# Will this change to a Trainium2 kernel pass its check?

The kernel runs 3 model parts in a row (fastc, vitl, phimoe) on the 8 cores of one Trainium2 chip. It is written with Tile and Bass and kept as a source tree under src/, which a build step joins into one file. The check builds it, runs it in the instruction-level simulator with the race detector on, and compares the outputs with a reference. The source before the change passes.

## The change

~~~diff
--- a/src/common/consts.py
+++ b/src/common/consts.py
@@ -8,20 +8,20 @@
         self.pick = at("pick", [128, 4, WIDE], BF16)
         self.half = at("half", [128, 8], F32)
         self.tops = at("tops", [128, 4, 128], BF16)
-    def make(self, m):
+    def make(self, m, done):
         g, pool = m.nc.gpsimd, m.pool
         pool.wait(pool.did(g.memset(self.ident[:, :], 0.0)))
         first = pool.did(g.affine_select(out=self.ident[:, :], in_=self.ident[:, :], compare_op=ALU.not_equal, fill=1.0, base=0,
                                          pattern=[[-1, 128]], channel_multiplier=1))
-        pool.did(g.memset(self.half[:, :], -0.5))
-        pool.did(g.memset(self.tops[:, :, :], 0.0))
+        done.at(first, self.ident)
+        done.at(pool.did(g.memset(self.half[:, :], -0.5)), self.half)
         pool.wait(pool.did(g.memset(self.pick[:, :, :], 0.0)))
-        pool.did(g.affine_select(out=self.pick[:, :, :], in_=self.pick[:, :, :], compare_op=ALU.not_equal, fill=1.0, base=0,
-                                 pattern=[[-32, 4], [0, WIDE]], channel_multiplier=1))
+        done.at(pool.did(g.affine_select(out=self.pick[:, :, :], in_=self.pick[:, :, :], compare_op=ALU.not_equal, fill=1.0, base=0,
+                                         pattern=[[-32, 4], [0, WIDE]], channel_multiplier=1)), self.pick)
         pool.wait(first)
-        pool.did(g.tensor_scalar(self.minus[:, :], self.ident[:, :], -1.0, None, ALU.mult))
-    def all(self):
-        return [self.ident, self.minus, self.pick, self.half, self.tops]
+        done.at(pool.did(g.tensor_scalar(self.minus[:, :], self.ident[:, :], -1.0, None, ALU.mult)), self.minus, self.ident)
+    def make_rest(self, m, done):
+        done.at(m.pool.did(m.nc.gpsimd.memset(self.tops[:, :, :], 0.0)), self.tops)
 def add_row(m, out, rows, j, n, first=True, last=False):
     return m.nc.tensor.matmul(out, lhsT=m.const.pick[:, j, 0:n], rhs=rows, start=first, stop=last)
 
--- a/src/fastc/start.py
+++ b/src/fastc/start.py
@@ -47,20 +47,21 @@
         load_first(m, f, done)
         load_rest(m, f, done, stream)
     with section(m, "constants") as done:
-        f.norm.clear(m)
-        m.const.make(m)
-        for t in (*(x[:, :] for x in f.norm.xn), f.mix_got[:, :, :]):
-            m.pool.did(nc.gpsimd.memset(t, 0.0))
-        done.pool = [*m.const.all(), f.norm.mv, f.mix_got]
+        cleared = f.norm.clear(m)
+        m.const.make(m, done)
         for x in f.norm.xn:
-            done.at(m.pool.now(), x)
+            done.at(pool.did(nc.gpsimd.memset(x[:, :], 0.0)), x)
+        m.const.make_rest(m, done)
+        done.at(pool.did(nc.gpsimd.memset(f.mix_got[:, :, :], 0.0)), f.mix_got)
+        done.at(cleared, f.norm.mv)
     with section(m, "first_norm") as done:
-        keep_warm(m, 11)
+        act.did(nc.scalar.activation(out=f.rinv[:, 0:1], in_=m.const.half[0:ROWS, 0:1], func=ACT.Silu))
+        done.at(f.early.turn(m, 5), f.early.cols, m.arena.pairs[2])
+        keep_warm(m, 8)
         pe.did(nc.tensor.matmul(m.arena.bank(0)[:, 0:128], lhsT=m.const.ident[:, :], rhs=m.const.ident[:, :], start=True, stop=True))
-        act.did(nc.scalar.activation(out=f.rinv[:, 0:1], in_=m.const.half[0:ROWS, 0:1], func=ACT.Silu))
         for g, t in enumerate(f.norm.norm_both(m, [lambda g=g: (f.xin[:, g, :], None) for g in range(GROUPS)], EPS)):
             done.at(t, f.norm.xn[g])
-        done.pe = [m.const.ident, m.const.pick, m.arena.pairs[0]]
+        done.pe = [f.early.rows, m.const.ident, m.const.pick, m.arena.pairs[0], m.arena.pairs[2]]
         done.act = [m.const.half, f.rinv]
         done.dve = [f.xin, *f.norm.own()]
         done.pool = [m.const.half, f.norm.mv, f.norm.rstd]
@@ -68,12 +69,11 @@
     def __init__(self, m, f):
         self.m, self.f = m, f
     def before(self):
-        m, f = self.m, self.f
-        ticks = [c.turn(m, bank, scaled) for c, bank, scaled in ((f.early, 5, ()), (f.taps, 4, (("taps", 0, 36, 0.5),)))]
-        m.act.wait(ticks[0])
-        m.dve.wait(ticks[1])
+        pass
     def emit(self):
         m, f, nc, dve = self.m, self.f, self.m.nc, self.m.dve
+        self.taps = f.taps.turn(m, 4, (("taps", 0, 36, 0.5),))
+        dve.wait(self.taps)
         for k in range(4):
             for j in range(TAPS):
                 dve.did(nc.vector.tensor_scalar(f.diag[:, k, j, :], m.const.ident[:, :], f.taps("taps", 4 * j + k), None, ALU.mult))
@@ -87,6 +87,7 @@
         self.made = dve.now()
     def later(self, tick):
         m, f, nc, act = self.m, self.f, self.m.nc, self.m.act
+        m.pe.wait(self.taps)
         for j in range(2):
             for g in range(2):
                 self.trig = act.did(nc.scalar.copy(out=f.trig[:, j, g, :, :], in_=f.angles[:, j, g, :].unsqueeze(1).to_broadcast([80, 4, 32])))
@@ -108,7 +109,7 @@
         act.did(nc.scalar.copy(out=f.trigT[:, :, :].rearrange("p j t -> p (j t)"), in_=m.arena.bank16(1)[:, 0 : 2 * OWN]))
     def last(self, done):
         f, m = self.f, self.m
-        done.pe += [f.early.rows, f.taps.rows, f.late.rows, f.trig]
+        done.pe += [f.taps.rows, f.late.rows, f.trig]
         done.at(self.wqk, f.wqk, f.wq, f.wk)
         done.act += [f.trig, f.angles, f.late.cols, f.trigT, m.arena.pairs[0]]
         done.at(self.made, f.diag, f.taps.cols, m.const.ident, m.const.minus, f.rot, f.qT, f.kT, f.V)
--- a/src/schedule.py
+++ b/src/schedule.py
@@ -24,7 +24,7 @@
 from src.vitl.state import Vitl
 def fastc(m, f, v, h, stream):
     start(m, f, stream)
-    ffn(m, f, f.xin, "f1", f.f1up, f.f1down, Meanwhile(m, f), then_norm(m, f, EPS), 3)
+    ffn(m, f, f.xin, "f1", f.f1up, f.f1down, Meanwhile(m, f), then_norm(m, f, EPS), 5)
     with opened(m, [f.qT[0:64, :], f.kT[0:64, :]], 2) as cc:
         queries_keys(m, f)
         cc.send(*to_heads(f))
~~~

## Review

The change moves constant set-up, the early turn and the taps turn in src/fastc/start.py. What do lines 1 to 80 of src/fastc/start.py look like before the change: which sections, waits and ticks do they hold?

~~~text
$ cat -n src/fastc/start.py | sed -n '1,80p'
1	from src.common.engines import section
2	from src.common.names import ACT, ALU
3	from src.common.stream import hold
4	from src.common.warm import keep_warm
5	from src.fastc.config import EPS, GROUPS, HALO, OWN, ROWS, TAPS
6	def load_first(m, f, done):
7	    nc, x, edge = m.nc, m.ins["fastc_x"], m.tc.alloc_semaphore("in_edges")
8	    in_x = m.tc.alloc_semaphore("in_x")
9	    q, pid, p = nc.sync, m.pid, nc.scalar.partition_id()
10	    for queue, out, first, n in ((q, f.xin[HALO:ROWS, 0, :], pid * OWN, 80), (nc.scalar, f.xin[0:80, 1, :], p * OWN + 80, 80),
11	                                 (q, f.xin[0:HALO, 0, :], ((pid + 7) & 7) * OWN + (OWN - HALO), HALO), (nc.scalar, f.xin[80:ROWS, 1, :], ((p + 1) & 7) * OWN, HALO)):
12	        queue.dma_start(out=out, in_=x[m.ds(first, n), :]).then_inc(in_x, 16)
13	    f.early.load(m, done, nc.scalar)
14	    f.taps.load(m, done, nc.scalar)
15	    table = nc.inline_tensor(m.np.array([[r > 0, r < 7] for r in range(8)], dtype="float32"), name="fc_edges")
16	    q.dma_start(out=f.mask[:, :], in_=table[m.ds(pid, 1), :].to_broadcast([128, 2])).then_inc(edge, 16)
17	    done.more.update({(in_x, 64): [f.xin], (edge, 16): [f.mask]})
18	def load_rest(m, f, done, stream):
19	    q, i = m.nc.sync, m.ins
20	    in_rows, in_angles = (m.tc.alloc_semaphore("in_" + k) for k in ("rows", "angles"))
21	    stream.emit(done, 0, 1)
22	    for k in f.row_at:
23	        m.nc.scalar.dma_start(out=f.row_in(k), in_=i["fastc_" + k][0:512].unsqueeze(0)).then_inc(in_rows, 16)
24	    r = f.late.n - 8
25	    f.late.load(m, done, q, [(f.late.rows[r : r + 8, 64 * c : 64 * c + 64], i["fastc_b_" + k].rearrange("(h e) -> h e", e=64)) for c, k in enumerate("qk")])
26	    for j, k in enumerate(("fastc_cos", "fastc_sin")):
27	        q.dma_start(out=f.angles[:, j, :, :], in_=i[k].rearrange("(g p) n -> p g n", p=80)).then_inc(in_angles, 16)
28	    stream.emit(done, 2, 3)
29	    done.more.update({(in_rows, 16 * len(f.row_at)): [f.rows], (in_angles, 32): [f.angles]})
30	def load_small(m, f, v, h):
31	    with section(m, "load_small") as done:
32	        hold(m, (f.mix_got,))
33	        in_out, q = m.tc.alloc_semaphore("in_out_rows"), m.nc.sync
34	        for k, t in f.bc.items():
35	            q.dma_start(out=t[:, :], in_=m.ins["fastc_" + k].unsqueeze(0).to_broadcast([ROWS, 512])).then_inc(in_out, 16)
36	        done.more[(in_out, 32)] = [*f.bc.values(), f.mix_got]
37	        v.load(m, done)
38	        h.load(m, done)
39	def start(m, f, stream):
40	    nc, pe, act, pool = m.nc, m.pe, m.act, m.pool
41	    with section(m, "zeros") as done:
42	        for t in (f.early.rows[:, :], f.late.rows[:, :], f.rows[:, :, :]):
43	            m.dve.did(nc.vector.memset(t, 0.0))
44	        done.at((m.dve, 1), f.early.rows)
45	        done.dve = [f.rows, f.late.rows]
46	    with section(m, "first_loads") as done:
47	        load_first(m, f, done)
48	        load_rest(m, f, done, stream)
49	    with section(m, "constants") as done:
50	        f.norm.clear(m)
51	        m.const.make(m)
52	        for t in (*(x[:, :] for x in f.norm.xn), f.mix_got[:, :, :]):
53	            m.pool.did(nc.gpsimd.memset(t, 0.0))
54	        done.pool = [*m.const.all(), f.norm.mv, f.mix_got]
55	        for x in f.norm.xn:
56	            done.at(m.pool.now(), x)
57	    with section(m, "first_norm") as done:
58	        keep_warm(m, 11)
59	        pe.did(nc.tensor.matmul(m.arena.bank(0)[:, 0:128], lhsT=m.const.ident[:, :], rhs=m.const.ident[:, :], start=True, stop=True))
60	        act.did(nc.scalar.activation(out=f.rinv[:, 0:1], in_=m.const.half[0:ROWS, 0:1], func=ACT.Silu))
61	        for g, t in enumerate(f.norm.norm_both(m, [lambda g=g: (f.xin[:, g, :], None) for g in range(GROUPS)], EPS)):
62	            done.at(t, f.norm.xn[g])
63	        done.pe = [m.const.ident, m.const.pick, m.arena.pairs[0]]
64	        done.act = [m.const.half, f.rinv]
65	        done.dve = [f.xin, *f.norm.own()]
66	        done.pool = [m.const.half, f.norm.mv, f.norm.rstd]
67	class Meanwhile:
68	    def __init__(self, m, f):
69	        self.m, self.f = m, f
70	    def before(self):
71	        m, f = self.m, self.f
72	        ticks = [c.turn(m, bank, scaled) for c, bank, scaled in ((f.early, 5, ()), (f.taps, 4, (("taps", 0, 36, 0.5),)))]
73	        m.act.wait(ticks[0])
74	        m.dve.wait(ticks[1])
75	    def emit(self):
76	        m, f, nc, dve = self.m, self.f, self.m.nc, self.m.dve
77	        for k in range(4):
78	            for j in range(TAPS):
79	                dve.did(nc.vector.tensor_scalar(f.diag[:, k, j, :], m.const.ident[:, :], f.taps("taps", 4 * j + k), None, ALU.mult))
80	        zero = [dve.did(nc.vector.memset(t, 0.0)) for t in (f.rot[:, :], f.qT[:, :], f.kT[:, :])][-1]
~~~

Lines 1 to 80 show the sections and that before() used to wait act on the early tick and dve on the taps tick; section is imported from src/common/engines.py. How does a section collect its releases, and what do did, wait and at do exactly?

~~~text
$ cat -n src/common/engines.py | sed -n '1,60p'
1	from contextlib import contextmanager
2	class Line:
3	    def __init__(self, sem, engine):
4	        self.engine, self.sem, self.n, self.seen = engine, sem, 0, {}
5	    def did(self, ins):
6	        ins.then_inc(self.sem, 1)
7	        self.n += 1
8	        return self, self.n
9	    def wait(self, *ticks):
10	        for tick in ticks:
11	            if tick is None:
12	                continue
13	            line, n = tick
14	            if self.seen.get(line, 0) < n:
15	                self.engine.wait_ge(line.sem, n)
16	                self.seen[line] = n
17	    def now(self):
18	        return self, self.n
19	class Done:
20	    def __init__(self):
21	        self.pe, self.act, self.dve, self.pool, self.more = [], [], [], [], {}
22	    def at(self, tick, *tensors):
23	        line, n = tick
24	        self.more.setdefault((line.sem, n), []).extend(tensors)
25	@contextmanager
26	def section(m, name):
27	    lines = {"pe": m.pe, "act": m.act, "dve": m.dve, "pool": m.pool}
28	    for line in lines.values():
29	        line.n, line.seen = 0, {}
30	    done, table = Done(), {}
31	    with m.tc.tile_critical(name=name, done=table):
32	        yield done
33	        for key, line in lines.items():
34	            tensors = getattr(done, key)
35	            assert line.n > 0 or not tensors, (name, key)
36	            if line.n:
37	                table.setdefault((line.sem, line.n), []).extend(whole(t) for t in tensors)
38	        for key, tensors in done.more.items():
39	            table.setdefault(key, []).extend(whole(t) for t in tensors)
40	def whole(t):
41	    return t[(slice(None),) * len(t.shape)]
42	class Banks:
43	    def __init__(self, m, banks):
44	        self.m, self.banks, self.turn, self.free = m, banks, 0, {}
45	    def take(self):
46	        b = self.banks[self.turn % len(self.banks)]
47	        self.turn += 1
48	        self.m.pe.wait(self.free.get(b))
49	        return b
50	    def give(self, b, tick):
51	        self.free[b] = tick
~~~

The engines file showed that every section resets its counts and hands a table of (semaphore, count) to tensors to tile_critical. Where are clear, turn, norm_both and the tensors early, taps and rinv defined in src/, and who else calls turn, const.all and const.make?

~~~text
$ grep -rnE 'def clear|def turn|def norm_both|\.turn\(|\.early|\.taps|rinv|const\.all|const\.make|def all' src
src/vitl/project.py:8:def turn_bias(m, v):
src/vitl/state.py:17:        self.rinv = at("vl_rinv", [128, 4], F32)
src/vitl/fold.py:7:        self.v.cols.turn(self.m, 5, line=self.m.act)
src/vitl/enter.py:35:        act.did(nc.scalar.activation(out=v.rinv[:, 0:1], in_=m.const.half[:, 0:1], func=ACT.Exp))
src/vitl/enter.py:40:        done.act = [v.rinv, m.const.half, v.kT, v.bias, m.arena.pairs[1]]
src/vitl/attend.py:26:        a = Attention(m, 0.125, *items(m, v), v.rinv, m.const.tops)
src/vitl/attend.py:29:        m.act.did(m.nc.scalar.activation(out=v.rinv[:, 3:4], in_=m.const.half[:, 0:1], func=ACT.Silu))
src/vitl/attend.py:31:        done.act = [v.rinv, m.const.half]
src/vitl/attend.py:34:        done.dve = [m.const.tops, v.rinv, v.mix_send, m.arena.pairs[3]]
src/common/consts.py:23:    def all(self):
src/common/columns.py:19:    def turn(self, m, bank, scaled=(), line=None):
src/common/memory.py:25:    "fc_rinv": (60896, "start", "attend"),
src/common/memory.py:76:    "vl_rinv": (209536, "enter", "vattend"),
src/common/attention.py:5:    def __init__(self, m, scale, maxes, rows, exps, mixes, rinv, tops):
src/common/attention.py:6:        self.m, self.scale, self.rinv, self.tops, self.read = m, scale, rinv, tops, {}
src/common/attention.py:67:            rinv = self.rinv[0:rows, 0:groups].unsqueeze(2)
src/common/attention.py:69:            dve.wait(dve.did(nc.vector.reciprocal(rinv, got[:, :, 64:65])))
src/common/attention.py:70:            self.norm = dve.did(nc.vector.tensor_tensor(out=send, in0=got[:, :, 0:64], in1=rinv.to_broadcast([rows, groups, 64]), op=ALU.mult))
src/common/norms.py:11:    def clear(self, m):
src/common/norms.py:30:    def norm_both(self, m, made, eps):
src/phimoe/prepare.py:16:        dve.wait(h.cols.turn(m, 5))
src/fastc/start.py:13:    f.early.load(m, done, nc.scalar)
src/fastc/start.py:14:    f.taps.load(m, done, nc.scalar)
src/fastc/start.py:42:        for t in (f.early.rows[:, :], f.late.rows[:, :], f.rows[:, :, :]):
src/fastc/start.py:44:        done.at((m.dve, 1), f.early.rows)
src/fastc/start.py:51:        m.const.make(m)
src/fastc/start.py:54:        done.pool = [*m.const.all(), f.norm.mv, f.mix_got]
src/fastc/start.py:60:        act.did(nc.scalar.activation(out=f.rinv[:, 0:1], in_=m.const.half[0:ROWS, 0:1], func=ACT.Silu))
src/fastc/start.py:64:        done.act = [m.const.half, f.rinv]
src/fastc/start.py:72:        ticks = [c.turn(m, bank, scaled) for c, bank, scaled in ((f.early, 5, ()), (f.taps, 4, (("taps", 0, 36, 0.5),)))]
src/fastc/start.py:79:                dve.did(nc.vector.tensor_scalar(f.diag[:, k, j, :], m.const.ident[:, :], f.taps("taps", 4 * j + k), None, ALU.mult))
src/fastc/start.py:99:        act.wait(f.late.turn(m, 0, line=act))
src/fastc/start.py:111:        done.pe += [f.early.rows, f.taps.rows, f.late.rows, f.trig]
src/fastc/start.py:114:        done.at(self.made, f.diag, f.taps.cols, m.const.ident, m.const.minus, f.rot, f.qT, f.kT, f.V)
src/fastc/final.py:18:def turn_out(m, f, g):
src/fastc/state.py:12:        self.early = Columns(m, "fc_early", [(k, v(k)) for k in KEYS_EARLY])
src/fastc/state.py:14:        self.taps = Columns(m, "fc_taps", [("taps", v("taps").rearrange("j f -> (j f)"))])
src/fastc/state.py:41:        self.rinv = at("fc_rinv", [ROWS, 4], F32)
src/fastc/state.py:56:        return (self.early if key in KEYS_EARLY else self.late)(key, k)
src/fastc/conv.py:58:        def turned_mix(g):
(48 lines in all)
~~~

The grep placed turn in src/common/columns.py, clear and norm_both in src/common/norms.py, and the memory table in src/common/memory.py. Which engine does turn copy with, what does it wait for, and what does it return?

~~~text
$ cat -n src/common/columns.py | sed -n '1,50p'
1	from src.common.names import BF16, F32
2	class Columns:
3	    def __init__(self, m, name, vectors, spare=0):
4	        self.at, rows = {}, 0
5	        for key, v in vectors:
6	            self.at[key] = rows
7	            rows += v.shape[0] // 128
8	        rows += spare
9	        assert rows <= 128
10	        self.name, self.vectors, self.n = name, vectors, rows
11	        self.rows = m.arena.at(name + "_rows", [128, 128], BF16)
12	        self.cols = m.arena.at(name + "_cols", [128, rows], F32)
13	    def load(self, m, done, queue, more=()):
14	        moves = [(self.rows[self.at[k] : self.at[k] + v.shape[0] // 128, :], v.rearrange("(k p) -> k p", p=128)) for k, v in self.vectors]
15	        sem = m.tc.alloc_semaphore("in_" + self.name)
16	        for out, src in [*moves, *more]:
17	            queue.dma_start(out=out, in_=src).then_inc(sem, 16)
18	        done.more[(sem, 16 * (len(moves) + len(more)))] = [self.rows]
19	    def turn(self, m, bank, scaled=(), line=None):
20	        out = m.arena.bank16(bank)[:, 0 : self.n]
21	        t = m.pe.did(m.nc.tensor.transpose(out, self.rows[0 : self.n, :], m.const.ident[0 : self.n, 0 : self.n]))
22	        if line is m.act:
23	            m.act.wait(t)
24	            return m.act.did(m.nc.scalar.copy(out=self.cols[:, :], in_=out))
25	        m.dve.wait(t)
26	        t = m.dve.did(m.nc.vector.tensor_copy(out=self.cols[:, :], in_=out))
27	        for key, k, n, factor in scaled:
28	            m.dve.wait(t)
29	            c = self.cols[:, self.at[key] + k : self.at[key] + k + n]
30	            t = m.dve.did(m.nc.vector.tensor_scalar(c, c, factor, None, m.alu.mult))
31	        return t
32	    def __call__(self, key, k=0):
33	        c = self.at[key] + k
34	        return self.cols[:, c : c + 1]
~~~

The columns file showed turn copying with dve unless line is act and transposing with const.ident. What does clear in src/common/norms.py return, and which engines does norm_both use, with which waits?

~~~text
$ cat -n src/common/norms.py | sed -n '1,80p'
1	from src.common.names import ACT, ALU, BF16, F32
2	class Norm:
3	    def __init__(self, m, name, rows, groups, width, first=0):
4	        self.rows, self.groups, self.width, self.p = rows, groups, width, slice(first, first + rows)
5	        self.parts = max(1, width // 512)
6	        at = m.arena.at
7	        self.stats = at(name + "_stats", [128, groups, self.parts, 6], F32)
8	        self.mv = at(name + "_mv", [128, groups, 2], F32)
9	        self.rstd = at(name + "_rstd", [128, groups], F32)
10	        self.xn = [at(f"{name}_xn{g}", [128, width], BF16) for g in range(groups)]
11	    def clear(self, m):
12	        return m.pool.did(m.nc.gpsimd.memset(self.mv[:, :, :], 1.0))
13	    def part(self, m, g, c, x, ready):
14	        m.dve.wait(ready)
15	        self.last = m.dve.did(m.nc.vector.bn_stats(out=self.stats[self.p, g, c, :], in_=x))
16	    def measure(self, m, g, eps):
17	        nc, dve, pool, p = m.nc, m.dve, m.pool, self.p
18	        dve.wait(self.last)
19	        dve.wait(dve.did(nc.vector.bn_aggr(out=self.mv[p, g, :], in_=self.stats[p, g, :, :])))
20	        pool.wait(dve.did(nc.vector.tensor_scalar(self.mv[p, g, 1:2], self.mv[p, g, 1:2], eps, None, ALU.add)))
21	        return pool.did(nc.gpsimd.tensor_tensor(self.rstd[:, g : g + 1], self.mv[:, g, 1:2], m.const.half[:, 0:1], ALU.pow))
22	    def rows_of(self, g):
23	        return self.mv[self.p, g, 0:1], self.rstd[self.p, g : g + 1]
24	    def apply(self, m, g, x, eps, root=None):
25	        m.dve.wait(root or self.measure(m, g, eps))
26	        return m.dve.did(m.nc.vector.tensor_scalar(self.xn[g][self.p, :], x, *self.rows_of(g), ALU.subtract, ALU.mult))
27	    def norm(self, m, g, x, eps, ready):
28	        self.part(m, g, 0, x, ready)
29	        return self.apply(m, g, x, eps)
30	    def norm_both(self, m, made, eps):
31	        x0, t = made[0]()
32	        self.part(m, 0, 0, x0, t)
33	        root = self.measure(m, 0, eps)
34	        x1, t1 = made[1]()
35	        first = self.apply(m, 0, x0, eps, root)
36	        self.part(m, 1, 0, x1, t1)
37	        return [first, self.apply(m, 1, x1, eps)]
38	    def own(self):
39	        return [self.stats, self.mv, self.rstd]
40	def in_turn(tiles, alone=False):
41	    half = tiles // 2
42	    return list(range(tiles)) if alone else [k for j in range(half) for k in (half + j, j)]
43	class Turner:
44	    def __init__(self, m, done, home, rows, p=None):
45	        self.m, self.done, self.home, self.rows, self.p, self.free = m, done, home, rows, p or slice(0, 128), [None, None]
46	        self.pitch = self.p.stop - self.p.start
47	    def flip(self, src, tiles, xn=None):
48	        m, half, ticks = self.m, tiles // 2, []
49	        for i in range(2):
50	            m.pe.wait(xn, self.free[i])
51	            for j in range(half):
52	                to = m.arena.bank16(6 + i)[:, j * self.pitch : (j + 1) * self.pitch]
53	                t = m.nc.tensor.transpose(to, src(i * half + j), m.const.ident[self.p, self.p])
54	            ticks.append(m.pe.did(t))
55	        self.flipped = ticks
56	        return ticks
57	    def _bank(self, i, half):
58	        return self.m.arena.bank16(6 + i)[:, 0 : half * self.pitch].rearrange("p (k t) -> p k t", t=self.pitch)
59	    def plain(self, out, tiles, cols=None):
60	        m, half, ticks, cols = self.m, tiles // 2, [], cols or slice(0, self.rows)
61	        for i, line in enumerate((m.act, m.dve)):
62	            line.wait(self.flipped[i])
63	            src, dst = self._bank(i, half)[:, :, cols], out[:, i * half : (i + 1) * half, :]
64	            self.free[i] = line.did(m.nc.scalar.copy(out=dst, in_=src) if i == 0 else m.nc.vector.tensor_copy(out=dst, in_=src))
65	            ticks += [self.free[i]] * half
66	            self.done.at(self.free[i], m.arena.pairs[3], self.home)
67	        return ticks
68	    def scaled(self, out, tiles, gain, bias, func=ACT.Identity, alone=False):
69	        m, half, ticks = self.m, tiles // 2, []
70	        for i in range(2):
71	            by_act = i == 0 or alone or func != ACT.Identity
72	            line = m.act if by_act else m.dve
73	            line.wait(self.flipped[i])
74	            for j in range(half):
75	                k, src = i * half + j, self._bank(i, half)[:, j, 0 : self.rows]
76	                if by_act:
77	                    t = m.nc.scalar.activation(out=out[:, k, :], in_=src, func=func, scale=gain(k), bias=bias(k))
78	                else:
79	                    t = m.nc.vector.tensor_scalar(out[:, k, :], src, gain(k), bias(k), ALU.mult, ALU.add)
80	                ticks.append(line.did(t))
~~~

The norms file showed clear returning its tick. Which pages or lines under docs/ describe tile_critical, its done table and what its completion semaphores mean for later readers?

~~~text
$ grep -rnE 'tile_critical|done=' docs
(library or docs, not printed)
~~~

The grep pointed to docs/trainium-docs/programming-models/02-tile.md, lines 118 to 160. By those rules, what does an engine wait for at entry, and what does a second key for one tensor mean?

~~~text
$ cat -n docs/trainium-docs/programming-models/02-tile.md | sed -n '116,172p'
(library or docs, not printed)
~~~

The page showed that with done= Tile lets each instruction in a body start after previous accesses to its tensors as their dependences require, and has subsequent code wait for the listed value where it depends on how the body used a listed tile, several keys for one tile all needing to be reached, with order inside a body left to the kernel. Where does src/ define ffn and call before, emit, later, between, end and last?

~~~text
$ grep -rnE 'def ffn|then_norm|\.before\(|\.emit\(m|\.emit\(\)|\.later\(|\.between\(|\.end\(|\.last\(|bank\(4|bank\(5|Banks\(|pairs\[2\]' src
src/vitl/last.py:35:        own.end()
src/vitl/mlp.py:9:        self.done, self.banks, self.made, self.used = done, Banks(self.m, (0, 1, 2, 3)), {}, {}
src/vitl/mlp.py:51:        own.end()
src/vitl/project.py:19:    halves = [(m.arena.bank(4 + c), slice(512 * c, 512 * c + 512)) for c in range(2)]
src/vitl/project.py:32:    x = m.arena.pairs[2][:, :, :].rearrange("p b c -> p (b c)")
src/vitl/project.py:36:        done.at(pe.now(), v.mix_got, v.b_o, v.xr, v.mixT, v.wo, m.arena.pairs[2])
src/vitl/project.py:49:        done.dve = [v.mixT, v.cols.cols, v.xb, v.b_down, *s.own(), *s.xn, m.arena.pairs[2]]
src/vitl/fold.py:28:        done.act += [v.cols.cols, self.m.arena.pairs[2]]
src/vitl/enter.py:31:        emit([m.arena.bank(4)[:, 0:64], m.arena.bank(5)[:, 0:64]], 1, 1, 16, lambda t: t[:, 0:64].rearrange("p (r t) -> p r t", r=1))
src/vitl/enter.py:46:        banks = Banks(m, (6, 7, 0, 2))
src/vitl/enter.py:61:        done.act = [v.kT, v.V, v.bias, m.arena.pairs[1], m.arena.pairs[2]]
src/schedule.py:7:from src.fastc.ffn import ffn, then_norm
src/schedule.py:27:    ffn(m, f, f.xin, "f1", f.f1up, f.f1down, Meanwhile(m, f), then_norm(m, f, EPS), 3)
src/common/attention.py:9:        self.ring, self.norm = Banks(m, (4, 5, 6)), None
src/phimoe/leave.py:26:        own.end()
src/phimoe/prepare.py:21:        nc, pe, dve, ps = m.nc, m.pe, m.dve, m.arena.bank(4)[0:64, 0:OWN]
src/phimoe/prepare.py:44:        done.dve = [h.ones, h.cols.cols, h.mask, h.rot, h.tiles16, m.const.ident, m.const.minus, m.arena.pairs[2]]
src/phimoe/attend.py:72:        own.end()
src/fastc/conv.py:10:        add_row(m, m.arena.bank(4 + g)[0:ROWS, :], *f.row(key), ROWS)
src/fastc/conv.py:12:        ps, ticks = m.arena.bank(4 + g)[0:ROWS, :], hT(g)
src/fastc/conv.py:19:        t = dve.did(nc.vector.tensor_tensor(f.x[:, g, :], m.arena.bank(4 + g)[0:ROWS, :], f.x[:, g, :], ALU.add))
src/fastc/conv.py:21:            done.at(t, m.arena.pairs[2])
src/fastc/conv.py:29:    gates, values, (rows, at) = Banks(m, (0, 1)), Banks(m, (2, 3)), f.row("b_pw1")
src/fastc/conv.py:76:                ps = m.arena.bank(4 + g)[:, t * 128 : t * 128 + 128]
src/fastc/conv.py:80:            conved.append((m.arena.bank(4 + g)[0:ROWS, :], pe.did(last)))
src/fastc/ffn.py:21:def ffn(m, f, x, tag, up, down, meanwhile, tail, warm, now=(0, 1)):
src/fastc/ffn.py:26:        meanwhile.before()
src/fastc/ffn.py:33:        meanwhile.emit()
src/fastc/ffn.py:34:        hid = up_tiles(m, f, up, tag, hT, Banks(m, (0, 1, 2, 3)))
src/fastc/ffn.py:35:        meanwhile.later(hid[1])
src/fastc/ffn.py:39:            ps = m.arena.bank(4 + g)[0:ROWS, :]
src/fastc/ffn.py:48:                meanwhile.between()
src/fastc/ffn.py:49:        meanwhile.end()
src/fastc/ffn.py:50:        done.pe += [*up, *down, f.rows, m.const.ident, m.const.pick, f.hid, m.arena.pairs[2]]
src/fastc/ffn.py:54:        meanwhile.last(done)
src/fastc/ffn.py:57:    t = m.dve.did(m.nc.vector.scalar_tensor_tensor(f.x[:, g, :], m.arena.bank(4 + g)[0:ROWS, :], 0.5, x[:, g, :], ALU.mult, ALU.add))
src/fastc/ffn.py:58:    done.at(t, m.arena.pairs[2], x.tensor if hasattr(x, "tensor") else x)
src/fastc/ffn.py:60:def then_norm(m, f, eps):
src/fastc/qkv.py:53:            ps = m.arena.bank(4 + g)[0:HALF, :]
src/fastc/qkv.py:60:        done.pe = [m.const.pick, f.rows, f.hT, f.wv, m.arena.pairs[2]]
(41 lines in all)
~~~

The grep put ffn in src/fastc/ffn.py, with before at line 26, emit at 33, later at 35, down banks 4 + g at 39 and the done.pe list at 50. What runs on each engine there, and which waits guard early.cols and bank 4?

~~~text
$ cat -n src/fastc/ffn.py | sed -n '1,80p'
1	from src.common.consts import add_row
2	from src.common.engines import Banks, section
3	from src.common.names import ACT, ALU
4	from src.common.norms import Turner, in_turn
5	from src.common.warm import keep_warm
6	from src.fastc.config import GROUPS, HIDDEN, ROWS
7	def add_bias(m, out, rows, r, n):
8	    return m.nc.tensor.matmul(out, lhsT=rows[:, :], rhs=m.const.ident[:, r : r + 1].to_broadcast([128, n]), start=False, stop=True)
9	def up_tiles(m, f, up, tag, hT, banks):
10	    nc, pe, act, ticks = m.nc, m.pe, m.act, []
11	    for t in range(16):
12	        b, w, c = banks.take(), up[t * len(up) // 16], t * 128 % (HIDDEN // len(up))
13	        ps = m.arena.bank(b)[:, 0 : GROUPS * ROWS].rearrange("p (g t) -> p g t", g=GROUPS)
14	        for i, k in enumerate(in_turn(4)):
15	            pe.wait(hT[0][k], hT[1][k])
16	            last = nc.tensor.matmul(ps, lhsT=w[:, k, c : c + 128], rhs=f.hT[:, :, k, :], start=i == 0, stop=i == 3)
17	        act.wait(pe.did(last))
18	        ticks.append(act.did(nc.scalar.activation(out=f.hid[:, :, t, :], in_=ps, func=ACT.Silu, bias=f.cols(f"b_{tag}up", t))))
19	        banks.give(b, ticks[t])
20	    return ticks
21	def ffn(m, f, x, tag, up, down, meanwhile, tail, warm, now=(0, 1)):
22	    nc, pe, act, s = m.nc, m.pe, m.act, f.norm
23	    rows, columns = 16 // len(down), f.early if tag == "f1" else f.late
24	    row, at = f.row("b_" + tag + "down")
25	    with section(m, "ffn_" + tag) as done:
26	        meanwhile.before()
27	        turner, hT = Turner(m, done, f.hT, ROWS), []
28	        for g in range(GROUPS):
29	            turner.flip(lambda k: s.xn[g][:, 128 * k : 128 * k + 128], 4)
30	            done.at(pe.now(), s.xn[g])
31	            keep_warm(m, 3 if g else warm, 3)
32	            hT.append(turner.scaled(f.hT[:, g, :, :], 4, lambda k: f.cols("g_" + tag, k), lambda k: f.cols("b_" + tag, k), alone=g == 0))
33	        meanwhile.emit()
34	        hid = up_tiles(m, f, up, tag, hT, Banks(m, (0, 1, 2, 3)))
35	        meanwhile.later(hid[1])
36	        done.at(pe.now(), f.hT, m.arena.pairs[0], m.arena.pairs[1])
37	        done.at(act.now(), m.arena.pairs[0], m.arena.pairs[1])
38	        for g in range(GROUPS):
39	            ps = m.arena.bank(4 + g)[0:ROWS, :]
40	            add_row(m, ps, row, at, ROWS)
41	            for k in range(16):
42	                pe.wait(hid[k])
43	                last = nc.tensor.matmul(ps, lhsT=f.hid[:, g, k, :], rhs=down[k // rows][:, k % rows, :], start=False, stop=k == 15)
44	            made = pe.did(last)
45	            if g in now:
46	                join(m, f, done, x, g, made, tail)
47	            if g == 0:
48	                meanwhile.between()
49	        meanwhile.end()
50	        done.pe += [*up, *down, f.rows, m.const.ident, m.const.pick, f.hid, m.arena.pairs[2]]
51	        done.act += [columns.cols, f.hid]
52	        done.dve += [f.x, *s.own(), columns.cols]
53	        done.pool += [s.rstd, s.mv, m.const.half]
54	        meanwhile.last(done)
55	def join(m, f, done, x, g, made, tail):
56	    m.dve.wait(made)
57	    t = m.dve.did(m.nc.vector.scalar_tensor_tensor(f.x[:, g, :], m.arena.bank(4 + g)[0:ROWS, :], 0.5, x[:, g, :], ALU.mult, ALU.add))
58	    done.at(t, m.arena.pairs[2], x.tensor if hasattr(x, "tensor") else x)
59	    tail(done, g, t)
60	def then_norm(m, f, eps):
61	    def tail(done, g, tick):
62	        done.at(f.norm.norm(m, g, f.x[:, g, :], eps, tick), f.norm.xn[g])
63	    return tail
~~~

In src/fastc/ffn.py, later runs at line 35 before the bank 4 add_row at line 40, so its new PE wait on self.taps guards bank 4; early.cols is read by f.cols. Where does src/common/memory.py place early, taps, rinv and norm tensors, and with which lifetimes?

~~~text
$ cat -n src/common/memory.py | sed -n '1,62p'
1	STAGES = ("start", "ffn1", "heads", "attend", "conv", "ffn2", "out",
2	          "enter", "vattend", "keys", "project", "mlp",
3	          "pattend", "leave")
4	SLAB = 212_000
5	RING_AT, SLOT, RING = 61_440, 16_384, 8
6	FIXED_AT = RING_AT + RING * SLOT
7	PLAN = {
8	    "ident": (0, "start", "leave"),
9	    "minus": (256, "start", "keys"),
10	    "pick": (512, "start", "project"),
11	    "half": (1856, "start", "pattend"),
12	    "fc_early_rows": (2048, "start", "ffn1"),
13	    "fc_taps_rows": (3072, "start", "ffn1"),
14	    "fc_rows": (2432, "start", "heads"),
15	    "fc_bias_rows": (4096, "start", "ffn2"),
16	    "fc_angles": (9216, "start", "ffn1"),
17	    "fc_mix_got": (16000, "start", "conv"),
18	    "fc_n_stats": (18048, "start", "out"),
19	    "fc_n_mv": (18112, "start", "out"),
20	    "fc_n_rstd": (18144, "start", "out"),
21	    "fc_n_xn0": (18176, "start", "out"),
22	    "fc_n_xn1": (19200, "start", "out"),
23	    "fc_mask": (32704, "start", "conv"),
24	    "fc_xin": (32768, "start", "ffn1"),
25	    "fc_rinv": (60896, "start", "attend"),
26	    "tops": (210976, "start", "vattend"),
27	    "fc_early_cols": (2304, "ffn1", "ffn1"),
28	    "fc_cols": (2688, "ffn1", "ffn2"),
29	    "fc_taps_cols": (3328, "ffn1", "ffn1"),
30	    "fc_trig": (8192, "ffn1", "ffn1"),
31	    "fc_x": (9856, "ffn1", "out"),
32	    "fc_hT": (20224, "ffn1", "ffn2"),
33	    "fc_diag": (21568, "ffn1", "conv"),
34	    "fc_trigT": (30784, "ffn1", "heads"),
35	    "fc_rot": (31424, "ffn1", "heads"),
36	    "fc_hid": (34816, "ffn1", "ffn1", "ffn2", "ffn2"),
37	    "fc_wqk": (40960, "ffn1", "heads"),
38	    "fc_qT": (53760, "ffn1", "attend"),
39	    "fc_kT": (56352, "ffn1", "attend"),
40	    "fc_V": (58912, "ffn1", "attend"),
41	    "fc_raw": (32768, "heads", "heads"),
42	    "fc_straight": (35328, "heads", "heads"),
43	    "fc_turned": (36608, "heads", "heads"),
44	    "fc_qk": (49152, "heads", "attend"),
45	    "fc_v0": (51712, "heads", "attend"),
46	    "fc_v1": (52736, "heads", "attend"),
47	    "fc_mix_send": (13952, "attend", "conv"),
48	    "fc_PT0": (32768, "attend", "attend"),
49	    "fc_PT1": (36224, "attend", "attend"),
50	    "fc_rest": (60256, "attend", "attend"),
51	    "fc_part": (60768, "attend", "attend"),
52	    "fc_bc_g_out": (6144, "conv", "out"),
53	    "fc_bc_b_out": (7168, "conv", "out"),
54	    "fc_gate": (32768, "conv", "conv"),
55	    "fc_u": (35456, "conv", "conv"),
56	    "vl_c_all0": (51200, "conv", "enter"),
57	    "vl_c_all1": (56320, "conv", "enter"),
58	    "vl_rows": (208896, "conv", "ffn2"),
59	    "vl_bv": (209984, "conv", "out"),
60	    "vl_gb16": (209408, "conv", "out"),
61	    "ph_rows": (210496, "conv", "keys"),
62	    "ph_flag": (209440, "conv", "mlp"),
~~~

The memory table puts fc_early_cols at 2304, between fc_early_rows at 2048 and fc_rows at 2432. Does src/fastc/state.py show which keys are in early, and how f.cols picks between early and late?

~~~text
$ cat -n src/fastc/state.py | sed -n '1,70p'
1	from src.common.columns import Columns
2	from src.common.names import BF16, F32
3	from src.common.norms import Norm
4	from src.fastc.config import GROUPS, HALO, OWN, ROWS, TAPS, WINDOW
5	KEYS_EARLY = ["g_f1", "b_f1", "b_f1up"]
6	KEYS = ["g_a", "b_a", "g_c", "b_c", "b_pw1", "g_dw", "b_dw", "g_f2", "b_f2", "b_f2up"]
7	ROW_KEYS = ["b_f1down", "b_v", "b_o", "b_pw1", "b_pw2", "b_f2down"]
8	class Fastc:
9	    def __init__(self, m, stream):
10	        at, i = m.arena.at, m.ins
11	        v = lambda k: i["fastc_" + k]
12	        self.early = Columns(m, "fc_early", [(k, v(k)) for k in KEYS_EARLY])
13	        self.late = Columns(m, "fc", [(k, v(k)) for k in KEYS], spare=8)
14	        self.taps = Columns(m, "fc_taps", [("taps", v("taps").rearrange("j f -> (j f)"))])
15	        self.rows = at("fc_bias_rows", [128, 2, 512], BF16)
16	        self.row_at = {k: (32 * (j % 4), j // 4) for j, k in enumerate(ROW_KEYS)}
17	        self.bc = {k: at("fc_bc_" + k, [ROWS, 512], BF16) for k in ("g_out", "b_out")}
18	        self.x = at("fc_x", [ROWS, GROUPS, 512], F32)
19	        self.norm = Norm(m, "fc_n", ROWS, GROUPS, 512)
20	        self.hT = at("fc_hT", [128, GROUPS, 4, ROWS], BF16)
21	        self.diag = at("fc_diag", [128, 4, TAPS, 128], BF16)
22	        self.angles = at("fc_angles", [80, 2, 2, 32], BF16)
23	        self.trig = at("fc_trig", [80, 2, 2, 4, 32], BF16)
24	        self.trigT = at("fc_trigT", [128, 2, OWN], BF16)
25	        self.rot = at("fc_rot", [128, 128], BF16)
26	        self.mask = at("fc_mask", [128, 2], F32)
27	        self.xin = at("fc_xin", [ROWS, GROUPS, 512], BF16)
28	        self.hid = at("fc_hid", [128, GROUPS, 16, ROWS], BF16)
29	        self.raw = at("fc_raw", [128, 2, 320], BF16)
30	        self.straight = at("fc_straight", [128, 2, 2 * OWN], BF16)
31	        self.turned = at("fc_turned", [128, 2, 2 * OWN], BF16)
32	        self.wqk = at("fc_wqk", [128, 4, 8, 2, 64], BF16)
33	        self.qk = at("fc_qk", [128, 8, OWN], BF16)
34	        self.v = [at(f"fc_v{j}", [80, 8, 64], BF16) for j in range(2)]
35	        self.qT = at("fc_qT", [128, HALO + 1280 + HALO], BF16)
36	        self.kT = at("fc_kT", [128, 1280], BF16)
37	        self.V = at("fc_V", [128, 10, 66], BF16)
38	        self.rest = at("fc_rest", [128, 2, 128], BF16)
39	        self.PT = [at(f"fc_PT{j}", [128, 10 * WINDOW + 48], BF16) for j in range(2)]
40	        self.part = at("fc_part", [128, 10, 2], F32)
41	        self.rinv = at("fc_rinv", [ROWS, 4], F32)
42	        self.mix_send = at("fc_mix_send", [ROWS, 8, GROUPS, 64], BF16)
43	        self.mix_got = at("fc_mix_got", [128, GROUPS, 512], BF16)
44	        self.gate = at("fc_gate", [128, 4, WINDOW], F32)
45	        self.u = at("fc_u", [128, 4, 224], BF16)
46	        self.y0 = [at(f"fc_y0{j}", [ROWS, 512], BF16) for j in range(2)]
47	        self.cT = [at(f"fc_cT{j}", [128, 4, 80], BF16) for j in range(2)]
48	        add = stream.add
49	        self.f1up = [add(f"f1up{j}", 0, 4096 * j, v("w_f1up")[:, 512 * j : 512 * j + 512]) for j in range(4)]
50	        self.f1down = [add(f"f1down{j}", 1, 4096 * j, v("w_f1down")[512 * j : 512 * j + 512, :]) for j in range(4)]
51	        self.wq, self.wk, self.wv, self.wo = (add("fc_w" + c, 2, 4096 * j, v("w_" + c)) for j, c in enumerate("qkvo"))
52	        self.pw1, self.pw2 = add("pw1", 3, 0, v("w_pw1")), add("pw2", 3, 8192, v("w_pw2"))
53	        self.f2up = [add("f2up", 4, 0, v("w_f2up"))]
54	        self.f2down = [add("f2down", 5, 0, v("w_f2down"))]
55	    def cols(self, key, k=0):
56	        return (self.early if key in KEYS_EARLY else self.late)(key, k)
57	    def qk_bias(self, h):
58	        c = self.late.n - 8 + h
59	        return self.late.cols[:, c : c + 1]
60	    def gate_bias(self, t):
61	        return self.cols("b_pw1", 4 + t)
62	    def row_in(self, key):
63	        p, c = self.row_at[key]
64	        return self.rows[p : p + 1, c, :]
65	    def row(self, key):
66	        p, c = self.row_at[key]
67	        return self.rows[:, c, :], p // 32
~~~

State gives 24 columns times 4 bytes, ending at 2400, so writing early.cols during first_norm hits no start tensor. Hazards weighed: early.cols, bank 4, bank 5, finer pool ticks, PE and DVE order. Does the changed kernel pass the check?

## Verdict

1. The change moves early.turn into first_norm and taps.turn from before() to emit(), and gives constants their own pool ticks.
2. early.cols: ffn_f1 ordered its readers with act.wait(ticks[0]), and DVE with its taps wait. Now first_norm lists early.cols and bank 5's pair at early.turn's DVE tick; by page 02-tile line 153, subsequent code waits for the listed value where it depends on how a body with done= used a listed tile. early.rows and pairs[2] are also under done.pe. Closed.
3. Bank 4: ffn.py line 40 overwrites the taps transpose. The second hT tick now precedes the taps copy on DVE, so it no longer covers that read; later() runs at line 35 and adds pe.wait(self.taps). This risk weighs most, and the wait closes it. dve.wait(self.taps) guards the diag reads.
4. Finer keys: counting gives clear 1, ident 2 and 3, half 4, pick 5 and 6, minus 7, xn 8 and 9, tops 10, mix_got 11. Each listed value is the last write; ident also waits for 7, its read by minus. The largest value, 11, is listed.
5. Memory: early_cols spans 2304 to 2304 + 24 * 4 = 2400, after early_rows and below fc_rows at 2432.
6. Deadlock: DVE's first wait in first_norm needs the PE transpose, which needs ident and the early load, both from earlier sections. In ffn_f1, taps follows the flips on PE and hT on DVE; no cycle was found.
7. The kernel likely passes.

Forecast: passes.

## The check

~~~text
tile_stack_fastc_vitl_phimoe.py: 39 modules, 1868 lines
Relative error of output 0 in the simulator: 3.694e-03
Relative error of output 1 in the simulator: 4.543e-03
Relative error of output 2 in the simulator: 5.692e-03
1 passed
~~~

## What the pass rests on

The check passed with relative errors of 3.694e-03, 4.543e-03 and 5.692e-03. The PE wait on self.taps in later() looks the most load-bearing. Does the race detector in lib/ judge by recorded order between engines or by the simulated times, and where does RaceCondition stand?

~~~text
$ grep -rnE 'RaceCondition|race_detect|happens.before|vector.clock' lib/concourse
(library or docs, not printed)
~~~

In the changed source, which lines of src/fastc/start.py hold the taps waits, and does the text of the wait in later() occur once?

~~~text
$ grep -rnE taps src/fastc/start.py
14:    f.taps.load(m, done, nc.scalar)
75:        self.taps = f.taps.turn(m, 4, (("taps", 0, 36, 0.5),))
76:        dve.wait(self.taps)
79:                dve.did(nc.vector.tensor_scalar(f.diag[:, k, j, :], m.const.ident[:, :], f.taps("taps", 4 * j + k), None, ALU.mult))
90:        m.pe.wait(self.taps)
112:        done.pe += [f.taps.rows, f.late.rows, f.trig]
115:        done.at(self.made, f.diag, f.taps.cols, m.const.ident, m.const.minus, f.rot, f.qT, f.kT, f.V)
~~~

The grep pointed to lib/concourse/race_detector.pyi, lines 41 to 44, where RaceCondition and PsumBankConflict stand, and the wait occurs once, at start.py line 90; whether recorded order or time decides was not shown. What does that stub say on PsumBankConflict, and on whether recorded order or time decides?

~~~text
$ cat -n lib/concourse/race_detector.pyi | sed -n '1,80p'
(library or docs, not printed)
~~~

The stub gives two cases of PsumBankConflict, a RaceCondition: unordered accesses by two engines to one bank and quadrant, and writes to one bank by two Tensor Engine matmuls of different row tiles. In the first case order seems to decide; the full rule was not shown. Without start.py line 90, does the detector find the taps copy on DVE against the PE matmul into bank 4?

The PE wait on self.taps in later() orders DVE's copy of the transposed taps out of bank 4 before add_row writes bank 4 in ffn_f1. Since the taps turn now follows the second group's hT work on DVE, the hT ticks that PE waits for in up_tiles come before that copy, and the hid ticks come from ACT. Without the wait nothing in those lines orders the DVE read against the PE write, and the run should fail as a data race on bank 4, even if the copy is finished long before in simulated time.

~~~diff
--- a/src/fastc/start.py
+++ b/src/fastc/start.py
@@ -87,7 +87,6 @@
         self.made = dve.now()
     def later(self, tick):
         m, f, nc, act = self.m, self.f, self.m.nc, self.m.act
-        m.pe.wait(self.taps)
         for j in range(2):
             for g in range(2):
                 self.trig = act.did(nc.scalar.copy(out=f.trig[:, j, g, :, :], in_=f.angles[:, j, g, :].unsqueeze(1).to_broadcast([80, 4, 32])))
~~~

Data race: the race detector should raise RaceCondition or its subclass PsumBankConflict in ffn_f1, naming bank 4 (banks45), between DVE's tensor_copy of the taps and PE's add_row matmul from src/fastc/ffn.py line 40.

~~~text
tile_stack_fastc_vitl_phimoe.py: 39 modules, 1867 lines
E   concourse.bass_interp.WorkerRaceCondition: Worker process crashed during simulation: 1 (exit code 1), 2 (exit code 1), 3 (exit code 1), 4 (exit code 1), 5 (exit code 1), 6 (exit code 1), 7 (exit code 1), 8 (exit code 1)
E   Worker 1 raised bass_rust.PsumBankConflict: PSUM bank conflict (core 0): PE WRITE(banks45) and the earlier DVE READ(banks45) both use PSUM bank 4, partitions 0-31, and nothing orders them: the earlier instruction is DVE instruction #15 and engine PE is only synchronized with DVE instructions through #14. Two engines may not access one 2048-byte PSUM bank within the same 32-partition quadrant at the same time, reads included and whether or not their bytes overlap (here partitions 0-127 on DVE and 0-83 on PE): the bank is one single-ported RAM per partition and the hardware does not arbitrate. On trn2 the NEFF runs to completion and NRT reports TRAINIUM_NC_ERROR_TYPE_PSUM_COLLISION (NRT_EXEC_COMPLETED_WITH_ERR, code 1004), a colliding read can return corrupted data and a colliding Activation or DVE write is mostly dropped; measured for every pairing of a PE write, an Activation read or write and a DVE read or write in one block, clean across quadrants and across banks. Order the two with a semaphore wait, or put them on different banks. (neuron-cc's scheduler fences such pairs, in 
E   Prior Instruction I-442 : DVE TensorCopy wait:S[did_pe]>=2 out=[dt.float32@timed_kernel/fc_taps_cols_108_set:[[36, 128], [1, 36]]] in=[dt.bfloat16@banks45_set:[[2048, 128], [1, 36]]]  update:S[did_dve]++1 layer=timed_kernel
E   Current Instruction I-608 :  PE Matmult wait:S[in_rows]>=96 out=[dt.float32@banks45_set:[[1024, 84], [1, 512]]] in=[dt.bfloat16@timed_kernel/fc_bias_rows_109_set:[[1024, 128], [1, 512]], dt.bfloat16@timed_kernel/pick_96_set:[[672, 128], [1, 84]]] start_tensor_calc=True stop_tensor_calc=False tile_size=(128, 128) tile_position=(0, 0)  layer=timed_kernel
E   Prior READ AP: PhysicalAccessPattern(ap=[[2048, 128], [1, 36]], offset=0, dtype=dt.bfloat16, dynamic_ap_info=None, memref='banks45', memsetref='banks45_set', shape_register=None, bass_ap=None)
E   Current WRITE AP: PhysicalAccessPattern(ap=[[1024, 84], [1, 512]], offset=0, dtype=dt.float32, dynamic_ap_info=None, memref='banks45', memsetref='banks45_set', shape_register=None, bass_ap=None)
E   Prior Instruction Traceback:
E     File "test_sim_stack_fastc_vitl_phimoe.py", line 1161, in test_tile_stack_fastc_vitl_phimoe
E       _rtest()
E     File "test_sim_stack_fastc_vitl_phimoe.py", line 867, in test_tile_stack_fastc_vitl_phimoe
E       _ret = tile_stack_fastc_vitl_phimoe_kernel(tc, ins, outs)
E     File "src/main.py:12, in tile_stack_fastc_vitl_phimoe_kernel
E       schedule__run(common_machine__Machine(tc, ins, outs))
E     File "src/schedule.py:102, in schedule__run
E       schedule__fastc(m, f, v, h, stream)
E     File "src/schedule.py:27, in schedule__fastc
E       fastc_ffn__ffn(m, f, f.xin, "f1", f.f1up, f.f1down, fastc_start__Meanwhile(m, f), fastc_ffn__then_norm(m, f, fastc_config__EPS), 5)
E     File "src/fastc/ffn.py:33, in fastc_ffn__ffn
E       meanwhile.emit()
E     File "src/fastc/start.py:75, in emit
E       self.taps = f.taps.turn(m, 4, (("taps", 0, 36, 0.5),))
E     File "src/common/columns.py:26, in turn
E       t = m.dve.did(m.nc.vector.tensor_copy(out=self.cols[:, :], in_=out))
E   Current Instruction Traceback:
E     File "test_sim_stack_fastc_vitl_phimoe.py", line 1161, in test_tile_stack_fastc_vitl_phimoe
E       _rtest()
E     File "test_sim_stack_fastc_vitl_phimoe.py", line 867, in test_tile_stack_fastc_vitl_phimoe
E       _ret = tile_stack_fastc_vitl_phimoe_kernel(tc, ins, outs)
E     File "src/main.py:12, in tile_stack_fastc_vitl_phimoe_kernel
E       schedule__run(common_machine__Machine(tc, ins, outs))
E     File "src/schedule.py:102, in schedule__run
E       schedule__fastc(m, f, v, h, stream)
E     File "src/schedule.py:27, in schedule__fastc
E       fastc_ffn__ffn(m, f, f.xin, "f1", f.f1up, f.f1down, fastc_start__Meanwhile(m, f), fastc_ffn__then_norm(m, f, fastc_config__EPS), 5)
E     File "src/fastc/ffn.py:40, in fastc_ffn__ffn
E       common_consts__add_row(m, ps, row, at, fastc_config__ROWS)
E     File "src/common/consts.py:26, in common_consts__add_row
E       return m.nc.tensor.matmul(out, lhsT=m.const.pick[:, j, 0:n], rhs=rows, start=first, stop=last)
E   (The other workers' errors are in this exception's `raised`, and on stderr.)
1 failed
~~~

## Why

The change moves the taps turn in src/fastc/start.py from before() to emit(), so in ffn_f1 DVE copies the taps out of bank 4 after its hT work for the second group. The hT ticks that PE waits for in up_tiles therefore no longer cover that copy; pe.wait(self.taps) in later() covers it, ahead of add_row into bank 4. The changed kernel passed. With that one line removed, worker 1 raised PsumBankConflict: PE was synchronized with DVE through #14, while the taps TensorCopy was #15. The runs do not isolate the moved early turn or the constants' separate pool ticks.

In these versions, the bank 4 overwrite held where PE had first waited for a DVE tick later than the taps copy, and failed where PE's DVE waits stopped short of it.

Read before the verdict: src/fastc/start.py:1-80, src/common/engines.py:1-60, src/common/columns.py:1-50, src/common/norms.py:1-80, docs/trainium-docs/programming-models/02-tile.md:116-172, src/fastc/ffn.py:1-80, src/common/memory.py:1-62, src/fastc/state.py:1-70.
